# Will this change to a Trainium2 kernel pass its check?

The kernel runs 3 model parts in a row (pe, gru, lumina) on the 8 cores of one Trainium2 chip. It is written with Tile and Bass and kept as a source tree under src/, which a build step joins into one file. The check builds it, runs it in the instruction-level simulator with the race detector on, and compares the outputs with a reference. The source before the change passes.

## The change

~~~diff
--- a/src/common/banks.py
+++ b/src/common/banks.py
@@ -9,11 +9,13 @@
     ("max", (0, 1, 2, 3), "qkv", "att", ("tile", "q", "k")),
     ("score", (4, 5), "att", "att", ()),
     ("out", (6, 7), "att", "att", ()),
-    ("own", (2, 3), "wo", "wo", ()),
-    ("wo", (0, 1, 2, 3), "wo", "wo", ("own",)),
+    ("own", (2, 3), "att", "att", ("max",)),
+    ("wo", (0, 1, 2, 3), "wo", "wo", ()),
+    ("norm_b", (0, 1), "wo", "wo", ("wo",)),
+    ("wo_b", (6,), "wo", "wo", ()),
     ("norm", (4, 5), "wo", "wo", ()),
     ("mod", (7,), "wo", "up", ()),
-    ("warm_wo", (6,), "wo", "wo", ()),
+    ("warm_wo", (3,), "wo", "wo", ("wo",)),
     ("up", (0, 1, 2, 3, 6, 7, 4, 5), "up", "up", ("mod",)),
     ("down", (0, 1, 2, 3), "down", "down", ()),
     ("rows0", (4, 7), "gru_out", "gru_out", ()),
--- a/src/common/norm.py
+++ b/src/common/norm.py
@@ -16,7 +16,13 @@
     k.act.after(k.act, m)
     m = k.act.mark(nc.scalar.activation(out=rstd, in_=ln, func=ACT.Exp, scale=-0.5))
     return m
-def feature_norm(k, x, x_mark, parts, c, sq, ln, rstd, chunks, n, width, eps, banks, out, gain, bias, idle=None):
+def finish(steps):
+    while True:
+        try:
+            next(steps)
+        except StopIteration as end:
+            return end.value
+def feature_norm(k, x, x_mark, parts, c, sq, ln, rstd, chunks, n, width, eps, banks, out, gain, bias):
     nc, sb = k.nc, k.sb
     total = sums(k, parts, banks[0], n)
     mean = sb.bank(banks[0])[:, 0:n].unsqueeze(1).broadcast_to([P, chunks, n])
@@ -27,16 +33,13 @@
         centred[a] = k.dve.mark(
             nc.vector.scalar_tensor_tensor(out=c[:, a:b], in0=mean[:, a:b], scalar=-1.0 / width, in1=x[:, a:b], op0=ALU.mult, op1=ALU.add)
         )
-    if idle:
-        idle(0)
-    for a, b in ((0, half), (half, chunks)):
         k.act.after(k.dve, centred[a])
         m = k.act.mark(nc.scalar.activation(out=sq[:, a:b], in_=c[:, a:b], func=ACT.Square))
         squares += [(sq[:, i], k.act, m) for i in range(a, b)]
+    yield
     total = sums(k, squares, banks[1], n)
-    if idle:
-        idle(1)
     m = root(k, banks[1], n, total, width, eps, ln, rstd)
+    yield
     k.dve.after(k.act, m)
     k.dve.after(k.dve, centred[half])
     scaled = [k.dve.mark(nc.vector.tensor_mul(c[:, a:b], c[:, a:b], rstd.unsqueeze(1).broadcast_to([P, half, n]))) for a, b in ((0, half), (half, chunks))]
@@ -47,22 +50,23 @@
             last = affine(k, line, out[:, i], c[:, i], gain(i), bias(i))
         marks.append((line, last))
     return marks
-def short_norm(k, x_mark, x, xb, c, sq, ln, rstd, chunks, n, width, eps, banks, out, gain, bias, idle, follow):
+def short_norm(k, x_mark, x, xb, c, sq, ln, rstd, chunks, n, width, eps, banks, out, gain, bias, follow):
     nc, sb, half = k.nc, k.sb, chunks // 2
     wide = lambda column: column.unsqueeze(2).broadcast_to([P, column.shape[1], n])
     row = lambda ap, count=chunks: ap.unsqueeze(1).broadcast_to([P, count, n])
     total = sums(k, [(xb[:, i], k.dve, x_mark - 1) for i in range(chunks)], banks[0], n)
-    idle(0)
     k.dve.after(k.pe, total)
     k.dve.after(k.dve, x_mark)
     centred = k.dve.chain(nc.vector.scalar_tensor_tensor(out=c, in0=row(sb.bank(banks[0])[:, 0:n]), scalar=-1.0 / width, in1=x, op0=ALU.mult, op1=ALU.add))
     k.act.after(k.dve, centred)
     squared = k.act.mark(nc.scalar.activation(out=sq, in_=c, func=ACT.Square))
+    yield
     total = sums(k, [(sq[:, i], k.act, squared) for i in range(chunks)], banks[1], n)
-    idle(1)
     m = root(k, banks[1], n, total, width, eps, ln, rstd)
     k.dve.after(k.act, squared)
-    k.dve.chain(nc.vector.tensor_mul(c, c, wide(gain)))
+    gained = k.dve.mark(nc.vector.tensor_mul(c, c, wide(gain)))
+    yield
+    k.dve.after(k.dve, gained)
     k.dve.after(k.act, m)
     for i, part in enumerate((slice(0, half), slice(half, chunks))):
         k.dve.chain(nc.vector.tensor_mul(c[:, part], c[:, part], row(rstd, half)))
--- a/src/gru/layer.py
+++ b/src/gru/layer.py
@@ -6,7 +6,7 @@
     up = k.up_done
     for items, mark in ((load.input_weights(k), up[0]), (load.recurrent_weights(k), up[3]), (between, up[7]), (load.output_weights(k), up[7])):
         for key, out, in_ in items:
-            k.stream.push(key, out, in_, [(k.pe, mark)])
+            k.stream.push(key, out, in_, [(k.pe, mark), (k.dve, k.x2_moved)])
 def small_loads(k, free):
     batch = Batch(k.tc, "gru_small")
     for line, mark in free:
--- a/src/lumina/load.py
+++ b/src/lumina/load.py
@@ -9,9 +9,8 @@
     w, sb = k.ins["lumina_w_o"], k.sb
     return [("l_w_o0", sb.l_w_o[:, 0], w[0:128, :]), ("l_w_o1", sb.l_w_o[0:64, 1], w[128:192, :])]
 def mod_weights(k):
-    sb, src = k.sb, rows(k, "lumina_w_mod")
-    parts = ((sb.l_w_mod1, 768, 256), (sb.l_w_mod0, 0, 640), (sb.l_w_mod2, 640, 128), (sb.l_w_mod3, 1024, 128))
-    return [(f"l_mod{i}", dst[:, :, :], src[:, :, at : at + n]) for i, (dst, at, n) in enumerate(parts)]
+    src = rows(k, "lumina_w_mod")
+    return [(f"l_mod{i}", k.sb.l_w_mod[:, 4 * i : 4 * i + 4], src[:, 4 * i : 4 * i + 4]) for i in range(3)]
 def mlp_weights(k):
     sb, out = k.sb, []
     for key, dst, name in (("l_gate", sb.l_w_gate, "lumina_w_gate"), ("l_up", sb.l_w_up, "lumina_w_up")):
--- a/src/lumina/mod.py
+++ b/src/lumina/mod.py
@@ -16,13 +16,11 @@
     return k.pool.mark(nc.gpsimd.tensor_scalar_mul(sb.l_silu[:, :], sb.l_c0[:, :], 0.5))
 def chunk(k, j, silu):
     nc, sb = k.nc, k.sb
-    w, key, at = {5: (sb.l_w_mod2, "l_mod2", 0), 6: (sb.l_w_mod1, "l_mod0", 0), 7: (sb.l_w_mod1, "l_mod0", 1), 8: (sb.l_w_mod3, "l_mod3", 0)}.get(
-        j, (sb.l_w_mod0, "l_mod1", j)
-    )
     k.pe.after(k.pool, silu)
-    k.stream.wait(k.pe, key)
+    for i in range(3):
+        k.stream.wait(k.pe, f"l_mod{i}")
     for c in range(KC):
-        inst = nc.tensor.matmul(sb.bank(BANK)[:, j : j + 1], lhsT=w[:, c, at * P : (at + 1) * P], rhs=sb.l_silu[:, c : c + 1], start=(c == 0), stop=(c == KC - 1))
+        inst = nc.tensor.matmul(sb.bank(BANK)[:, j : j + 1], lhsT=sb.l_w_mod[:, c, j * P : (j + 1) * P], rhs=sb.l_silu[:, c : c + 1], start=(c == 0), stop=(c == KC - 1))
     return inst
 def columns(k, silu, blocks):
     for j in blocks:
--- a/src/lumina/output.py
+++ b/src/lumina/output.py
@@ -35,9 +35,13 @@
         chunks = slice(6 * half, 6 * half + 6)
         k.pool.after(k.dve, mark)
         k.x.gather(f"h2{'ab'[half]}", sb.l_h2all[:, :, chunks].rearrange("p r c t -> p r (c t)"), sb.l_h2[:, chunks].rearrange("p c t -> p (c t)"), (k.pool, "att1"))
-    norm.short_norm(
+    steps = norm.short_norm(
         k, x2_mark, sb.l_x2[:, :, :], sb.l_x2b[:, :, :], sb.l_c[:, :, :], sb.l_sq2[:, :, :], sb.l_rstd[:, 1], sb.l_rstd[:, 0], KC, OWN, WIDTH,
-        consts.eps(k, EPS), BANKS_NORM, sb.l_h2[:, :, :], sb.l_g2[:, :], mod.vector(k, SHIFT_M, 0, KC), lambda i: warm(k, BANK_SPARE, (4, 8)[i]), gather,
+        consts.eps(k, EPS), BANKS_NORM, sb.l_h2[:, :, :], sb.l_g2[:, :], mod.vector(k, SHIFT_M, 0, KC), gather,
     )
+    for count in (4, 8):
+        next(steps)
+        warm(k, BANK_SPARE, count)
+    norm.finish(steps)
     return x2_mark
 
--- a/src/lumina/plan.py
+++ b/src/lumina/plan.py
@@ -6,10 +6,7 @@
 ROWS = (
     ("l_w_qkv", W0, (P, 12, 576), BF, "down", "l_qkv"),
     ("l_w_o", W0 + 13824, (P, 2, 1536), BF, "down", "l_wo"),
-    ("l_w_mod0", A0 + 29184, (P, 12, 640), BF, "wo", "wo"),
-    ("l_w_mod3", A0 + 44544, (P, 12, 128), BF, "wo", "wo"),
-    ("l_w_mod1", 4096, (P, 12, 256), BF, "att", "wo"),
-    ("l_w_mod2", A0 + 20736, (P, 12, 128), BF, "wo", "wo"),
+    ("l_w_mod", W_DN + 32768, (P, 12, 1152), BF, "att", "wo"),
     ("l_w_gate", W0 + 47616, (P, 12, 512), BF, "gru", "l_ff"),
     ("l_w_up", W0 + 59904, (P, 12, 512), BF, "gru", "l_ff"),
     ("l_w_down", W0 + 72192, (P, 4, 1536), BF, "gru", "l_down"),
--- a/src/main.py
+++ b/src/main.py
@@ -17,7 +17,7 @@
         self.pool, self.sp = Line(tc, nc.gpsimd, "pool"), Line(tc, nc.sync, "sp")
         self.stream, self.x = Stream(tc, self.sp), Exchange(tc, nc)
         self.up_done, self.wo_done, self.down_done, self.cols, self.mod, self.norms, self.send_free = {}, 0, 0, 0, 0, None, 0
-        self.gains = 0
+        self.gains = self.x2_moved = 0
         self.sb = Arena(tc.nc, [*consts.ROWS, *vectors.ROWS, *pe_plan.ROWS, *gru_plan.ROWS, *lumina_plan.ROWS])
         consts.name_matrices(self.sb)
 def input_shard_spec():
--- a/src/pe/attention.py
+++ b/src/pe/attention.py
@@ -83,7 +83,7 @@
     k.pe.after(k.pool, p.blank)
     k.pe.after(k.act, n.copied[TILES - 1])
     return State(k)
-def run(k, p, s):
+def run(k, p, s, after_maxes):
     for i in (1, 2):
         p.turns[i, 1].hold(k.pe)
     for which in range(2):
@@ -104,6 +104,8 @@
             p.late[i]()
         while maxes and len(maxes) > beside - (i + 1) * beside / (len(units) - SPARE):
             maxes.pop(0)()
+            if not maxes:
+                after_maxes()
         if 2 <= i < len(units) + 2:
             job, t, tiles = units[i - 2]
             k.pe.after(k.dve, p.values[2])
--- a/src/pe/layer.py
+++ b/src/pe/layer.py
@@ -32,29 +32,23 @@
     k.pe.after(k.act, projected.tables)
     k.cols = vectors.turn(k, loads.late, project.BANK_SPARE)
     silu = mod.condition(k, (k.pool, k.cols))
-    attention.run(k, projected, s)
+    x_marks = []
+    attention.run(k, projected, s, lambda: x_marks.append(output.own_transposed(k, loads.own, s.max_ring.read[s.max_ring.count - 1])))
     k.sp.after(k.pe, projected.last)
     k.sp.after(k.pe, projected.turns[2, 0].turned)
     k.sp.after(k.dve, projected.turns[2, 0].raw)
     load.own_rows(k, loads.own)
-    for key, out, in_ in (*load.down_weights(k)[4:], *lumina_load.mod_weights(k)[:1]):
+    for key, out, in_ in lumina_load.mod_weights(k):
         k.stream.push(key, out, in_)
-    mod_loads = lumina_load.mod_weights(k)
-    k.x.departed(k.sp, k.x.sent)
-    for (key, out, in_), free in zip(mod_loads[1:3], ((k.pe, s.weighed[2, 1, 9]), (k.dve, s.divided[2, 1]))):
-        k.stream.push(key, out, in_, [free])
-    x_mark = output.own_transposed(k, loads.own, (s.max_ring.read[s.max_ring.count - 1],) * 2)
-    k.stream.push(*mod_loads[3], [(k.dve, x_mark)])
-    warm(k, attention.BANKS_SCORE[1], 7)
-    def idle(i):
-        if i == 0:
-            k.pe.after(k.dve, s.divided[2, 1])
-            mod.columns(k, silu, (6, 7))
-            warm(k, banks.of("warm_wo"), 4)
-        else:
-            k.mod = mod.columns(k, silu, (0, 1, 2, 3, 4, 5, 8))
-            warm(k, banks.of("warm_wo"), 4)
-    h2 = output.run(k, x_mark, s, idle)
+    for h in range(2):
+        k.pe.after(k.dve, s.divided[2, h])
+    def columns(*blocks):
+        def call():
+            k.mod = mod.columns(k, silu, blocks)
+        return call
+    h2 = output.run(k, x_marks[0], (columns(0, 1, 2), columns(3, 4, 5), columns(6, 7, 8)))
+    for key, out, in_ in load.down_weights(k)[4:]:
+        k.stream.push(key, out, in_, [(k.pe, k.mod)])
     tables.use(k, tables.GELU)
     act, x2_mark = mlp.up(k, h2, (mod.BANK, mod.send(k, k.mod, h2)))
     tables.use(k, tables.GATES)
--- a/src/pe/mlp.py
+++ b/src/pe/mlp.py
@@ -23,7 +23,8 @@
             k.up_done[j // 4] = k.pe.n
     bias = sb.v_bdls[:, :].unsqueeze(2).broadcast_to([P, KC, OWN])
     k.dve.after(*ready[-1])
-    return act, k.dve.mark(nc.vector.tensor_tensor(out=sb.pe_x2[:, :, :], in0=sb.pe_x2[:, :, :], in1=bias, op=ALU.add))
+    k.x2_moved = k.dve.mark(nc.vector.tensor_tensor(out=sb.pe_x2[:, :, :], in0=sb.pe_x2e[:, :, :], in1=bias, op=ALU.add))
+    return act, k.x2_moved
 def down(k, act, x2_mark, follow):
     nc, sb = k.nc, k.sb
     y = {}
--- a/src/pe/output.py
+++ b/src/pe/output.py
@@ -1,49 +1,78 @@
 from src.common import banks, consts, norm, vectors
 from src.common.names import ALU, P
 from src.pe.config import EPS, KC, OWN, WIDTH
-BANKS, BANKS_OWN, BANKS_NORM = banks.of("wo"), banks.of("own"), banks.of("norm")
+BANKS, BANK_B, BANKS_OWN, BANKS_NORM, BANKS_NORM_B = (banks.of(name) for name in ("wo", "wo_b", "own", "norm", "norm_b"))
+A, B = slice(0, P), slice(P, OWN)
 def own_transposed(k, batch, free):
     nc, sb = k.nc, k.sb
     batch.done(k.pe)
+    k.pe.after(*free)
     for half in range(2):
         ps = sb.bank_bf(BANKS_OWN[half])[:, 0 : 4 * OWN].rearrange("p (k t) -> p k t", k=4)
-        k.pe.after(*free[half])
         for i in range(4):
             c = 4 * half + i
             nc.tensor.transpose(ps[:, i, 0:P], sb.pe_xo[:, 0, c * P : (c + 1) * P], sb.k_ident[:, :])
             inst = nc.tensor.transpose(ps[:, i, P:OWN], sb.pe_xo[0:32, 1, c * P : (c + 1) * P], sb.k_ident[0:32, 0:32])
         k.dve.after(k.pe, k.pe.mark(inst))
-        mark = k.dve.mark(nc.vector.tensor_copy(sb.pe_xT[:, 4 * half : 4 * half + 4], ps))
+        rows, bias = slice(4 * half, 4 * half + 4), sb.v_bols[:, 4 * half : 4 * half + 4].unsqueeze(2).broadcast_to([P, 4, OWN])
+        k.dve.after(k.pool, k.cols)
+        mark = k.dve.mark(nc.vector.tensor_tensor(out=sb.pe_x2e[:, rows], in0=ps, in1=bias, op=ALU.add))
     return mark
-def run(k, x_mark, attention, idle):
+def first_tokens(k, x_mark):
     nc, sb = k.nc, k.sb
-    bias = sb.v_bols[:, :].unsqueeze(2).broadcast_to([P, KC, OWN])
-    k.dve.after(k.dve, x_mark)
-    k.dve.after(k.pool, k.cols)
-    for h in range(2):
-        k.dve.after(k.pe, attention.weighed[2, h, 9])
-    added = k.dve.mark(nc.vector.tensor_tensor(out=sb.pe_x2[:, :, :], in0=sb.pe_xT[:, :, :], in1=bias, op=ALU.add))
-    for j in range(3):
+    for j in range(2):
         k.x.arrived(k.pe, f"mix{j}")
     for i in range(2):
         k.stream.wait(k.pe, f"w_o{i}")
     k.pe.after(k.dve, x_mark)
+    k.dve.after(k.dve, x_mark)
     read, parts = {}, []
     for m in range(KC):
-        ps = sb.bank(BANKS[m % 4])[:, 0:OWN]
+        ps = sb.bank(BANKS[m % 4])[:, 0:P]
         k.pe.after(k.dve, read.get(m - 4))
         for r in range(KC):
-            inst = nc.tensor.matmul(ps, lhsT=sb.w_o[:, r, m * P : (m + 1) * P], rhs=sb.pe_mixall[:, r], start=(r == 0), stop=(r == KC - 1))
+            inst = nc.tensor.matmul(ps, lhsT=sb.w_o[:, r, m * P : (m + 1) * P], rhs=sb.pe_mixall[:, r, A], start=(r == 0), stop=(r == KC - 1))
         k.dve.after(k.pe, k.pe.mark(inst))
-        k.dve.after(k.dve, added)
-        read[m] = k.dve.mark(
-            nc.vector.scalar_tensor_tensor(out=sb.pe_x2[:, m], in0=ps, scalar=vectors.col(k, "pe_ls_a", m), in1=sb.pe_x2[:, m], op0=ALU.mult, op1=ALU.add)
-        )
+        x = sb.pe_x2e[:, m, A]
+        read[m] = k.dve.mark(nc.vector.scalar_tensor_tensor(out=x, in0=ps, scalar=vectors.col(k, "pe_ls_a", m), in1=x, op0=ALU.mult, op1=ALU.add))
         k.act.after(k.dve, read[m])
-        parts.append((sb.pe_x2b[:, m], k.act, k.act.mark(nc.scalar.copy(sb.pe_x2b[:, m], sb.pe_x2[:, m]))))
-    k.wo_done = k.pe.n
-    return norm.feature_norm(
-        k, sb.pe_x2[:, :, :], read[KC - 1], parts, sb.pe_c[:, :, :], sb.pe_sq[:, :, :], sb.pe_rstd[:, 1], sb.pe_rstd[:, 0], KC, OWN, WIDTH,
-        consts.eps(k, EPS), BANKS_NORM, sb.pe_h2[:, :, :], lambda i: vectors.col(k, "pe_g_m", i), lambda i: vectors.col(k, "pe_b_m", i), idle,
+        parts.append((sb.pe_x2b[:, m, A], k.act, k.act.mark(nc.scalar.copy(sb.pe_x2b[:, m, A], x))))
+    return read[KC - 1], parts
+def last_tokens(k):
+    nc, sb = k.nc, k.sb
+    k.x.arrived(k.pe, "mix2")
+    n = OWN - P
+    ps = sb.bank(BANK_B)[:, 0 : KC * n].rearrange("p (m t) -> p m t", t=n)
+    for m in range(KC):
+        for r in range(KC):
+            w = sb.w_o[:, r, m * P : (m + 1) * P]
+            inst = nc.tensor.matmul(ps[:, m], lhsT=w, rhs=sb.pe_mixall[:, r, B], start=m + r == 0, stop=r == KC - 1, skip_group_check=True)
+    k.wo_done = k.pe.mark(inst)
+    k.dve.after(k.pe, k.wo_done)
+    x, t, scale = sb.pe_x2e[:, :, B], sb.pe_cb[:, :, :], vectors.col(k, "pe_ls_a", 0, KC).unsqueeze(2).broadcast_to([P, KC, n])
+    k.dve.chain(nc.vector.tensor_mul(t, ps, scale))
+    k.dve.mark(nc.vector.tensor_add(sb.pe_x2b[:, :, B], t, x))
+    return k.dve.mark(nc.vector.tensor_add(x, t, x))
+def run(k, x_mark, beside):
+    sb, eps = k.sb, consts.eps(k, EPS)
+    mark, parts = first_tokens(k, x_mark)
+    first = norm.feature_norm(
+        k, sb.pe_x2e[:, :, A], mark, parts, sb.pe_c[:, :, :], sb.pe_sq[:, :, A], sb.pe_rstd[:, 1, A], sb.pe_rstd[:, 0, A], KC, P, WIDTH,
+        eps, BANKS_NORM, sb.pe_h2[:, :, A], lambda i: vectors.col(k, "pe_g_m", i), lambda i: vectors.col(k, "pe_b_m", i),
     )
+    next(first)
+    beside[0]()
+    mark, ready = last_tokens(k), []
+    next(first)
+    last = norm.short_norm(
+        k, mark, sb.pe_x2e[:, :, B], sb.pe_x2b[:, :, B], sb.pe_cb[:, :, :], sb.pe_sq[:, :, B], sb.pe_rstd[:, 1, B], sb.pe_rstd[:, 0, B], KC, OWN - P,
+        WIDTH, eps, BANKS_NORM_B, sb.pe_h2[:, :, B], vectors.col(k, "pe_g_m", 0, KC), vectors.col(k, "pe_b_m", 0, KC), lambda i, m: ready.append((k.dve, m)),
+    )
+    next(last)
+    beside[1]()
+    next(last)
+    marks = norm.finish(first)
+    beside[2]()
+    norm.finish(last)
+    return [marks[0], marks[1], ready[-1]]
 
--- a/src/pe/plan.py
+++ b/src/pe/plan.py
@@ -7,7 +7,7 @@
     ("w_o", W_O, (P, 8, 1024), BF, "start", "wo"),
     ("w_up", W_UP, (P, 8, 8, 512), BF, "start", "up"),
     ("w_dn", W_DN, (P, DN_HEAD, 1024), BF, "start", "down"),
-    ("w_dn_tail", W_DN + DN_HEAD * 2048, (P, 32 - DN_HEAD, 1024), BF, "att", "down"),
+    ("w_dn_tail", W_DN + DN_HEAD * 2048, (P, 32 - DN_HEAD, 1024), BF, "up", "down"),
     ("pe_x", X_TILES, (P, 10, 1024), BF, "start", "qkv"),
     ("pe_hT", A0, (P, 8, 1280), BF, "start", "qkv"),
     ("pe_hn", W_DN + 32768, (P, 4, 1024), BF, "start", "qkv"),
@@ -32,10 +32,11 @@
     ("pe_rl", A0 + 22720, (P, 512), F32, "att", "att"),
     ("pe_mix", A0 + 24768, (P, 8, 160), BF, "att", "wo"),
     ("pe_xo", A0 + 44544, (P, 2, 1024), BF, "att", "att"),
-    ("pe_xT", A0 + 52224, (P, 8, 160), BF, "att", "wo"),
-    ("pe_x2", A0, (P, 8, 160), F32, "wo", "down"),
+    ("pe_x2e", W_QKV, (P, 8, 160), F32, "att", "up"),
+    ("pe_x2", A0, (P, 8, 160), F32, "up", "down"),
     ("pe_x2b", A0 + 5120, (P, 8, 160), BF, "wo", "wo"),
-    ("pe_c", A0 + 7680, (P, 8, 160), F32, "wo", "wo"),
+    ("pe_c", A0 + 7680, (P, 8, 128), F32, "wo", "wo"),
+    ("pe_cb", A0 + 11776, (P, 8, 32), F32, "wo", "wo"),
     ("pe_sq", A0 + 12800, (P, 8, 160), BF, "wo", "wo"),
     ("pe_h2", A0 + 15360, (P, 8, 160), BF, "wo", "up"),
     ("pe_rstd", A0 + 17920, (P, 2, 160), F32, "wo", "wo"),
~~~

## Review

The diff moves l_w_mod to W_DN + 32768 and pe_x2e to W_QKV, and changes the phases of w_dn_tail. The plan hunk in src/pe/plan.py is the start: which tiles lie at W_DN, W_QKV and A0, and during which phases?

~~~text
$ cat -n src/pe/plan.py | sed -n '1,60p'
1	from src.common.names import BF, F32, P
2	W_QKV, W_O, W_UP, W_DN, A0 = 4096, 10240, 26624, 92160, 157696
3	X_TILES = W_DN + 45056
4	DN_HEAD = 16
5	ROWS = (
6	    ("w_qkv", W_QKV, (P, 3, 8, P), BF, "start", "qkv"),
7	    ("w_o", W_O, (P, 8, 1024), BF, "start", "wo"),
8	    ("w_up", W_UP, (P, 8, 8, 512), BF, "start", "up"),
9	    ("w_dn", W_DN, (P, DN_HEAD, 1024), BF, "start", "down"),
10	    ("w_dn_tail", W_DN + DN_HEAD * 2048, (P, 32 - DN_HEAD, 1024), BF, "att", "down"),
11	    ("pe_x", X_TILES, (P, 10, 1024), BF, "start", "qkv"),
12	    ("pe_hT", A0, (P, 8, 1280), BF, "start", "qkv"),
13	    ("pe_hn", W_DN + 32768, (P, 4, 1024), BF, "start", "qkv"),
14	    ("pe_qb", A0 + 20736, (P, 2, 2, 512), BF, "start", "qkv"),
15	    ("pe_t1", A0 + 26624, (P, 2, 512), BF, "start", "qkv"),
16	    ("pe_t2", W_DN + 40960, (P, 2, 512), BF, "start", "qkv"),
17	    ("pe_cvb", A0 + 28672, (P, P), F32, "start", "qkv"),
18	    ("pe_qa", A0 + 29184, (P, 2, 1280), BF, "start", "att"),
19	    ("pe_ka", A0 + 34304, (P, 2, 1280), BF, "start", "att"),
20	    ("pe_va", A0 + 39424, (P, 10, 256), BF, "start", "att"),
21	    ("pe_cosT", A0 + 44544, (P, 1280), BF, "start", "qkv"),
22	    ("pe_sinT", A0 + 47104, (P, 1280), BF, "start", "qkv"),
23	    ("pe_mixall", A0 + 49664, (P, 8, 160), BF, "start", "wo"),
24	    ("v_bqkv", A0 + 53504, (1, 3, P), BF, "start", "qkv"),
25	    ("pe_angn", A0 + 52224, (P, 2, 10, 32), BF, "start", "qkv"),
26	    ("pe_angx", W_DN + 43008, (P, 8, 2, 32, 2), BF, "start", "qkv"),
27	    ("pe_PT0", A0, (P, 10, 512), BF, "att", "att"),
28	    ("pe_PT1", A0 + 10240, (P, 10, 512), BF, "att", "att"),
29	    ("pe_m2", A0 + 20480, (P, 2, 4, 2), F32, "att", "att"),
30	    ("pe_m1", A0 + 20608, (P, 2, 4), BF, "att", "att"),
31	    ("pe_ln", A0 + 20672, (P, 512), F32, "att", "att"),
32	    ("pe_rl", A0 + 22720, (P, 512), F32, "att", "att"),
33	    ("pe_mix", A0 + 24768, (P, 8, 160), BF, "att", "wo"),
34	    ("pe_xo", A0 + 44544, (P, 2, 1024), BF, "att", "att"),
35	    ("pe_xT", A0 + 52224, (P, 8, 160), BF, "att", "wo"),
36	    ("pe_x2", A0, (P, 8, 160), F32, "wo", "down"),
37	    ("pe_x2b", A0 + 5120, (P, 8, 160), BF, "wo", "wo"),
38	    ("pe_c", A0 + 7680, (P, 8, 160), F32, "wo", "wo"),
39	    ("pe_sq", A0 + 12800, (P, 8, 160), BF, "wo", "wo"),
40	    ("pe_h2", A0 + 15360, (P, 8, 160), BF, "wo", "up"),
41	    ("pe_rstd", A0 + 17920, (P, 2, 160), F32, "wo", "wo"),
42	    ("pe_hid", A0 + 29184, (P, 32, 160), BF, "up", "down"),
43	    ("pe_y0", A0 + 19200, (P, 8, 160), BF, "down", "l_att"),
44	    ("pe_y0n", A0 + 21760, (P, 2, 1024), BF, "down", "l_qkv"),
45	)
~~~

The plan shows pe_x2e would fill 4096 to 9216 (8*160*4 = 5120 bytes) over w_qkv, and l_w_mod would start at pe_hn's offset W_DN + 32768. The diff now calls own_transposed inside attention.run, ahead of load.own_rows in the text of src/pe/layer.py. Where are own_rows, Batch, done and departed defined?

~~~text
$ grep -rnE 'own_rows|class Batch|class Stream|class Line|def done|def wait|def departed|def push|def after|loads\.own|own_transposed|class Exchange|Batch\(|tile_critical|no_gpsimd|priority' src
src/pe/output.py:5:def own_transposed(k, batch, free):
src/pe/layer.py:13:        self.early, self.late, self.consts, self.qkv = (Batch(tc, n) for n in ("early", "late", "consts", "qkv"))
src/pe/layer.py:14:        self.angles, self.own = Batch(tc, "angles"), Batch(tc, "own")
src/pe/layer.py:15:        self.x = [Batch(tc, f"x{t}") for t in range(TILES)]
src/pe/layer.py:39:    load.own_rows(k, loads.own)
src/pe/layer.py:46:    x_mark = output.own_transposed(k, loads.own, (s.max_ring.read[s.max_ring.count - 1],) * 2)
src/pe/load.py:14:def own_rows(k, batch):
src/gru/layer.py:11:    batch = Batch(k.tc, "gru_small")
src/common/sections.py:9:    with k.tc.tile_critical(name=name, done=done):
src/common/lines.py:1:class Line:
src/common/lines.py:15:    def after(self, line, value):
src/common/lines.py:19:class Batch:
src/common/lines.py:26:    def done(self, line):
src/common/stream.py:2:class Stream:
src/common/stream.py:8:    def push(self, key, out, in_, free=(), most=LANES):
src/common/stream.py:21:    def wait(self, line, key):
src/common/exchange.py:1:class Exchange:
src/common/exchange.py:23:    def departed(self, line, sent):
src/lumina/enter.py:32:    batch = Batch(k.tc, "l_angles")
~~~

The grep placed Batch.done at src/common/lines.py:26 and Batch at line 19; the body is not shown yet. Which count does done wait for: the one at the moment of the call, or a final one?

~~~text
$ cat -n src/common/lines.py | sed -n '1,40p'
1	class Line:
2	    def __init__(self, tc, engine, name):
3	        self.e, self.name = engine, name
4	        self.sem = tc.alloc_semaphore(f"line_{name}")
5	        self.n = 0
6	        self.seen = {}
7	    def mark(self, inst):
8	        inst.then_inc(self.sem, 1)
9	        self.n += 1
10	        return self.n
11	    def chain(self, inst):
12	        value = self.mark(inst)
13	        self.after(self, value)
14	        return value
15	    def after(self, line, value):
16	        if value and self.seen.get(line.name, 0) < value:
17	            self.e.wait_ge(line.sem, value)
18	            self.seen[line.name] = value
19	class Batch:
20	    def __init__(self, tc, name):
21	        self.name, self.sem, self.n = name, tc.alloc_semaphore(f"batch_{name}"), 0
22	    def load(self, engine, out, in_):
23	        engine.dma_start(out=out, in_=in_).then_inc(self.sem, 16)
24	        self.n += 16
25	        return self
26	    def done(self, line):
27	        if line.seen.get(self.name, 0) < self.n:
28	            line.e.wait_ge(self.sem, self.n)
29	            line.seen[self.name] = self.n
~~~

The same grep placed own_rows at src/pe/load.py:14 and its call at src/pe/layer.py:39. How many transfers does own_rows add to the batch, on which queue, and into which tile?

~~~text
$ cat -n src/pe/load.py | sed -n '1,50p'
1	from concourse import bass
2	from src.pe.config import TILES
3	from src.pe.plan import DN_HEAD
4	def x_and_weights(k, tiles, weights):
5	    names = iter(enumerate(("pe_w_q", "pe_w_k", "pe_w_v")))
6	    for t in range(TILES):
7	        tiles[t].load(k.nc.sync, k.sb.pe_x[:, t], k.ins["pe_x"][t * 128 : (t + 1) * 128, :])
8	        if t in (1, 2, 3):
9	            i, name = next(names)
10	            weights.load(k.nc.sync, k.sb.w_qkv[:, i], k.ins[name][:, :].rearrange("(p k) n -> p k n", k=8))
11	def angles(k, batch):
12	    for i, name in enumerate(("pe_cos", "pe_sin")):
13	        batch.load(k.nc.sync, k.sb.pe_angn[:, i], k.ins[name][:, :].rearrange("(t p) d -> p t d", p=128))
14	def own_rows(k, batch):
15	    nc, sb = k.nc, k.sb
16	    x = k.ins["pe_x"][:, :].rearrange("(i c b) d -> c i b d", c=8, b=16)
17	    mine = x[bass.ds(k.pid, 1)]
18	    batch.load(nc.sync, sb.pe_xo[:, 0], mine[0:1, 0:8].squeeze(0))
19	    batch.load(nc.sync, sb.pe_xo[0:32, 1], mine[0:1, 8:10].squeeze(0))
20	def output_weights(k):
21	    src = k.ins["pe_w_o"][:, :].rearrange("(k p) n -> p k n", p=128)
22	    return [(f"w_o{i}", k.sb.w_o[:, 4 * i : 4 * i + 4], src[:, 4 * i : 4 * i + 4]) for i in range(2)]
23	def up_weights(k):
24	    src = k.ins["pe_w_up"][:, :].rearrange("(k p) (g n) -> p g k n", p=128, n=512)
25	    return [(f"w_up{g}", k.sb.w_up[:, g], src[:, g]) for g in range(8)]
26	def down_weights(k):
27	    src = k.ins["pe_w_down"][:, :].rearrange("(j p) n -> p j n", p=128)
28	    head = DN_HEAD // 4
29	    out = [(f"w_dn{g}", k.sb.w_dn[:, 4 * g : 4 * g + 4], src[:, 4 * g : 4 * g + 4]) for g in range(head)]
30	    for g in range(head, 8):
31	        at = 4 * g - DN_HEAD
32	        out.append((f"w_dn{g}", k.sb.w_dn_tail[:, at : at + 4], src[:, 4 * g : 4 * g + 4]))
33	    return out
~~~

Batch.done waits for the count at its call and skips the wait at n = 0 (lines.py:26-29); own_rows adds 2*16 = 32, two DMAs on nc.sync into pe_xo (load.py:18-19). If the hook runs first, Batch.done gives PE no wait. Hazards: pe_xo read, l_w_mod over pe_x and pe_hn, pe_x2e lifetime, banks 2, 3 and 6, sync queue order. What do layer.py's lines order?

~~~text
$ cat -n src/pe/layer.py | sed -n '8,66p'
8	from src.pe import attention, first, load, mlp, output, project
9	from src.pe.config import TILES
10	class Loads:
11	    def __init__(self, k):
12	        tc = k.tc
13	        self.early, self.late, self.consts, self.qkv = (Batch(tc, n) for n in ("early", "late", "consts", "qkv"))
14	        self.angles, self.own = Batch(tc, "angles"), Batch(tc, "own")
15	        self.x = [Batch(tc, f"x{t}") for t in range(TILES)]
16	def start(k):
17	    loads = Loads(k)
18	    load.x_and_weights(k, loads.x, loads.qkv)
19	    consts.load(k, loads.consts)
20	    tables.use(k, tables.GATES)
21	    vectors.load_early(k, loads.early)
22	    load.angles(k, loads.angles)
23	    vectors.load_late(k, loads.late)
24	    return loads
25	def run(k):
26	    nc, sb = k.nc, k.sb
27	    loads = start(k)
28	    loads.x[TILES - 1].done(k.sp)
29	    for key, out, in_ in (*load.output_weights(k), *load.up_weights(k), *load.down_weights(k)[:4]):
30	        k.stream.push(key, out, in_)
31	    projected, s = first.run(k, loads)
32	    k.pe.after(k.act, projected.tables)
33	    k.cols = vectors.turn(k, loads.late, project.BANK_SPARE)
34	    silu = mod.condition(k, (k.pool, k.cols))
35	    attention.run(k, projected, s)
36	    k.sp.after(k.pe, projected.last)
37	    k.sp.after(k.pe, projected.turns[2, 0].turned)
38	    k.sp.after(k.dve, projected.turns[2, 0].raw)
39	    load.own_rows(k, loads.own)
40	    for key, out, in_ in (*load.down_weights(k)[4:], *lumina_load.mod_weights(k)[:1]):
41	        k.stream.push(key, out, in_)
42	    mod_loads = lumina_load.mod_weights(k)
43	    k.x.departed(k.sp, k.x.sent)
44	    for (key, out, in_), free in zip(mod_loads[1:3], ((k.pe, s.weighed[2, 1, 9]), (k.dve, s.divided[2, 1]))):
45	        k.stream.push(key, out, in_, [free])
46	    x_mark = output.own_transposed(k, loads.own, (s.max_ring.read[s.max_ring.count - 1],) * 2)
47	    k.stream.push(*mod_loads[3], [(k.dve, x_mark)])
48	    warm(k, attention.BANKS_SCORE[1], 7)
49	    def idle(i):
50	        if i == 0:
51	            k.pe.after(k.dve, s.divided[2, 1])
52	            mod.columns(k, silu, (6, 7))
53	            warm(k, banks.of("warm_wo"), 4)
54	        else:
55	            k.mod = mod.columns(k, silu, (0, 1, 2, 3, 4, 5, 8))
56	            warm(k, banks.of("warm_wo"), 4)
57	    h2 = output.run(k, x_mark, s, idle)
58	    tables.use(k, tables.GELU)
59	    act, x2_mark = mlp.up(k, h2, (mod.BANK, mod.send(k, k.mod, h2)))
60	    tables.use(k, tables.GATES)
61	    for line in (k.act, k.dve):
62	        k.x.departed(line, k.x.sent)
63	    gru_layer.prefetch(k, lumina_load.projection_weights(k))
64	    lumina_layer.prefetch_early(k)
65	    k.gains = mod.gains(k)
66	    entry = gru_layer.Entry(k, gru_layer.small_loads(k, [(k.pe, k.wo_done)]))
~~~

Hazard one turns on when the hook in attention.run fires, and the diff puts it in the maxes loop near line 107 of src/pe/attention.py. Does anything there make PE wait on the sync queue?

~~~text
$ cat -n src/pe/attention.py | sed -n '60,139p'
60	        s.weighed[j, h, u] = softmax.value_unit(k, sb.bank(BANKS_OUT[h])[:, 0:n], sb.pe_va[:, u, h * P : h * P + P], probs[:, u, 0:n], s.scored[job, t], u == 0, u == TILES - 1)
61	def invert(k, s, job):
62	    sb, (j, h) = k.sb, job
63	    n = CHUNKS[j][3]
64	    mine, sums = softmax.halves(h == 1)
65	    k.act.after(k.pe, s.weighed[j, h, TILES - 1])
66	    k.act.after(k.dve, s.divided.get((j - 1, h)))
67	    k.act.chain(softmax.log(k, sb.pe_ln[mine, 0:n], sb.bank(BANKS_OUT[h])[sums, 0:n]))
68	    s.inverse[job] = k.act.mark(softmax.inverse(k, sb.pe_rl[mine, 0:n], sb.pe_ln[mine, 0:n]))
69	def divide(k, s, job):
70	    sb, (j, h) = k.sb, job
71	    _, _, _, n, each, own = CHUNKS[j]
72	    mine = softmax.halves(h == 1)[0]
73	    src = sb.bank(BANKS_OUT[h])[mine, 0:n].rearrange("p (c w) -> p c w", w=each)
74	    rec = sb.pe_rl[mine, 0:n].rearrange("p (c w) -> p c w", w=each)
75	    k.dve.after(k.act, s.inverse[job])
76	    s.divided[job] = k.dve.mark(k.nc.vector.tensor_mul(sb.pe_mix[mine, :, own : own + each], src, rec))
77	    if h == 1:
78	        k.pool.after(k.dve, s.divided[job])
79	        k.x.scatter(f"mix{j}", sb.pe_mixall[:, :, own : own + each], sb.pe_mix[:, :, own : own + each])
80	def begin(k, p, n):
81	    for which in range(2):
82	        p.turns[0, which].hold(k.pe)
83	    k.pe.after(k.pool, p.blank)
84	    k.pe.after(k.act, n.copied[TILES - 1])
85	    return State(k)
86	def run(k, p, s):
87	    for i in (1, 2):
88	        p.turns[i, 1].hold(k.pe)
89	    for which in range(2):
90	        k.pe.after(k.act, p.raw[2, which])
91	    k.pe.after(*s.early_ring.read[s.early_ring.count - 1])
92	    tables.use(k, tables.ATTENTION)
93	    maxes = s.maxes
94	    units = [unit for job in JOBS for unit in units_of(job)]
95	    later = {}
96	    for call in p.beside:
97	        maxes.pop(0)()
98	        call()
99	    beside = len(maxes)
100	    for i in range(len(units) + 2 + LATER[-1]):
101	        if i < len(units):
102	            score(k, s, *units[i])
103	        if i in p.late:
104	            p.late[i]()
105	        while maxes and len(maxes) > beside - (i + 1) * beside / (len(units) - SPARE):
106	            maxes.pop(0)()
107	        if 2 <= i < len(units) + 2:
108	            job, t, tiles = units[i - 2]
109	            k.pe.after(k.dve, p.values[2])
110	            value(k, s, job, t, tiles)
111	            if t + tiles == TILES:
112	                later[i + LATER[0]] = lambda job=job: invert(k, s, job)
113	                later[i + LATER[1]] = lambda job=job: divide(k, s, job)
114	        if i in later:
115	            later[i]()
116	    return s
~~~

layer.py:35 runs attention.run ahead of own_rows at line 39, and the changed loop at attention.py:105-106 calls the hook inside attention.run, so the batch count is still 0; those lines put no sync wait on PE. What does the simulator report for such a read: a race, or a read of an unwritten or foreign tensor?

~~~text
$ grep -rnE '[Rr]ace.?(detect|cond|check)|uninit|unwritten|stale|garbage|never written|not been written|detect_race|poison' lib/concourse
(library or docs, not printed)
~~~

The other side is in the kernel: how the Arena places pe_xo in src and whether its phase 'att' and the phase 'qkv' of pe_cosT turn into separate tensors for the bytes at A0 + 44544. Which lines of src define Arena, bank and the phase handling?

~~~text
$ grep -rnE 'class Arena|def bank|def bank_bf|PHASES|alloc_sbuf|alloc_psum|critical|overlap|raise |assert |address|tensor_at|def section|sections\.' src
src/gru/steps.py:84:    assert not pieces
src/common/arena.py:16:class Arena:
src/common/arena.py:20:            assert a[1] % 32 == 0 and FIRST + a[1] + row_bytes(a[2], a[3]) <= END, a
src/common/arena.py:22:                assert not clash(a, b), (a, b)
src/common/arena.py:25:            self._whole[name] = nc.alloc_sbuf_tensor_at(name, list(shape), dtype, offset=FIRST + at)
src/common/arena.py:27:        self._psum = nc.alloc_psum_tensor("psum_banks", [P, 8 * BANK], F32)
src/common/arena.py:31:    def bank(self, first, count=1):
src/common/arena.py:33:    def bank_bf(self, first, count=1):
src/common/sections.py:9:    with k.tc.tile_critical(name=name, done=done):
src/common/banks.py:56:            assert not meet or other in rows[i][4], (other, name)
src/common/vectors.py:30:    assert i + count <= rows
src/build.py:87:            assert isinstance(n.ctx, ast.Load) and n.lineno == n.end_lineno, f"{at}: not supported"
~~~

The library grep listed bass.py:1412 (race detection on by default) and hw_specs.py:777-779 on drains, but no rule for classes; arena.py:25 shows fixed-offset tensors and line 22 a clash assertion, still unread. What do the docs say the simulator reports when an unordered read precedes, or follows, the write?

~~~text
$ grep -rnE 'race detect|data race|[Rr]aces|uninitiali[sz]ed|unwritten|another tensor|read before' docs
(library or docs, not printed)
~~~

The docs grep gave two leads: docs/SKILL.md:140 names concourse/bass_interp.py as the file of the default simulator, and memories/02-psum.md:206 describes bank conflicts; neither stated the class for unordered SBUF bytes. In bass_interp, which checks report an unordered read?

~~~text
$ grep -rnE '[Rr]ace[A-Z(]|class .*(Race|Error|Conflict|Uninit)|[Rr]ace condition|(other|another|different) (tensor|alloc)|[Uu]ninit|not written' lib/concourse/bass_interp.py
(library or docs, not printed)
~~~

The bass_interp grep showed a RaceCondition error class for workers. arena.py:22 asserts that rows do not clash, so placement is an open risk. Which rows outside names beginning with p live from a phase no later than up, and do any meet 4096 to 9216 or 124928 to 152576?

~~~text
$ grep -rnE '^ *\("[^p][a-z0-9_]*", .*, "(start|qkv|att|wo|up)", "' src
src/pe/plan.py:6:    ("w_qkv", W_QKV, (P, 3, 8, P), BF, "start", "qkv"),
src/pe/plan.py:7:    ("w_o", W_O, (P, 8, 1024), BF, "start", "wo"),
src/pe/plan.py:8:    ("w_up", W_UP, (P, 8, 8, 512), BF, "start", "up"),
src/pe/plan.py:9:    ("w_dn", W_DN, (P, DN_HEAD, 1024), BF, "start", "down"),
src/pe/plan.py:10:    ("w_dn_tail", W_DN + DN_HEAD * 2048, (P, 32 - DN_HEAD, 1024), BF, "att", "down"),
src/pe/plan.py:24:    ("v_bqkv", A0 + 53504, (1, 3, P), BF, "start", "qkv"),
src/common/banks.py:3:    ("tile", (0, 1), "start", "qkv", ()),
src/common/banks.py:4:    ("q", (2,), "start", "qkv", ()),
src/common/banks.py:5:    ("k", (3,), "start", "qkv", ()),
src/common/banks.py:7:    ("v", (6,), "start", "qkv", ()),
src/common/banks.py:8:    ("spare", (7,), "start", "qkv", ()),
src/common/banks.py:9:    ("max", (0, 1, 2, 3), "qkv", "att", ("tile", "q", "k")),
src/common/banks.py:10:    ("score", (4, 5), "att", "att", ()),
src/common/banks.py:11:    ("out", (6, 7), "att", "att", ()),
src/common/banks.py:12:    ("own", (2, 3), "wo", "wo", ()),
src/common/banks.py:13:    ("wo", (0, 1, 2, 3), "wo", "wo", ("own",)),
src/common/banks.py:14:    ("norm", (4, 5), "wo", "wo", ()),
src/common/banks.py:15:    ("mod", (7,), "wo", "up", ()),
src/common/banks.py:16:    ("warm_wo", (6,), "wo", "wo", ()),
src/common/banks.py:17:    ("up", (0, 1, 2, 3, 6, 7, 4, 5), "up", "up", ("mod",)),
src/common/consts.py:5:    ("k_mats", 0, (P, 4, P), BF, "start", "end"),
src/common/consts.py:6:    ("k_minus", 1024, (P, P), BF, "start", "end"),
src/common/consts.py:7:    ("k_neghalf", 3200, (P, 1), F32, "start", "end"),
src/common/consts.py:8:    ("k_eps", 3232, (P, 2), F32, "start", "end"),
src/common/consts.py:9:    ("k_32th", 3968, (P, 1), BF, "start", "end"),
src/common/vectors.py:16:    ("v_rows", 1792, (P, P), BF, "start", "att"),
src/common/vectors.py:17:    ("v_cols", 2048, (P, P), F32, "start", "end"),
src/common/vectors.py:18:    ("v_bols", 2560, (P, 8), F32, "start", "end"),
src/common/vectors.py:19:    ("v_bdls", 2592, (P, 8), F32, "start", "end"),
src/common/vectors.py:20:    ("v_ba", 2624, (P, 8), BF, "start", "end"),
src/common/vectors.py:21:    ("v_ga", 1536, (P, 8), BF, "start", "end"),
src/common/vectors.py:22:    ("v_gaf", 1568, (P, 8), F32, "start", "end"),
src/common/vectors.py:23:    ("v_cqk", 2656, (P, 2), F32, "start", "end"),
src/common/vectors.py:24:    ("v_st", 1600, (P, 3, 2, 6), F32, "start", "end"),
src/common/vectors.py:25:    ("v_mv", 1760, (P, 3, 2), F32, "start", "end"),
src/common/vectors.py:26:    ("v_rs", 3840, (P, 3), F32, "start", "end"),
src/lumina/plan.py:9:    ("l_w_mod0", A0 + 29184, (P, 12, 640), BF, "wo", "wo"),
src/lumina/plan.py:10:    ("l_w_mod3", A0 + 44544, (P, 12, 128), BF, "wo", "wo"),
src/lumina/plan.py:11:    ("l_w_mod1", 4096, (P, 12, 256), BF, "att", "wo"),
src/lumina/plan.py:12:    ("l_w_mod2", A0 + 20736, (P, 12, 128), BF, "wo", "wo"),
(50 lines in all)
~~~

The rows printed show w_qkv alone in 4096 to 9216 besides l_w_mod1, which the diff removes, but 10 of 50 lines were cut, so the clash assertion stays partly open. src/common/stream.py:2 holds Stream. What can stand ahead of own_rows on the sync queue, and does wait put any hold on PE that would cover pe_xo?

~~~text
$ cat -n src/common/stream.py | sed -n '1,40p'
1	LANES = 6
2	class Stream:
3	    def __init__(self, tc, sp):
4	        self.sp = sp
5	        self.sems = [tc.alloc_semaphore(f"stream_{i}") for i in range(LANES)]
6	        self.count = 0
7	        self.at = {}
8	    def push(self, key, out, in_, free=(), most=LANES):
9	        i, lane = self.count, self.count % LANES
10	        if i >= most:
11	            self.arrived(self.sp, i - most)
12	        for line, mark in free:
13	            self.sp.after(line, mark)
14	        self.sp.e.dma_start(out=out, in_=in_).then_inc(self.sems[lane], 16)
15	        self.at[key] = i
16	        self.count += 1
17	    def pieces(self, key, parts, free=(), most=LANES):
18	        for i, (out, in_) in enumerate(parts):
19	            self.push((key, i), out, in_, free, most)
20	        self.at[key] = self.count - 1, len(parts)
21	    def wait(self, line, key):
22	        last, count = self.at[key] if isinstance(self.at[key], tuple) else (self.at[key], 1)
23	        for i in range(max(last - count + 1, last - LANES + 1), last + 1):
24	            self.arrived(line, i)
25	    def arrived(self, line, i):
26	        lane, value = i % LANES, 16 * (i // LANES + 1)
27	        name = f"stream_{lane}"
28	        if line.seen.get(name, 0) < value:
29	            line.e.wait_ge(self.sems[lane], value)
30	            line.seen[name] = value
~~~

stream.py:10-14 put earlier loads ahead of own_rows on the sync queue, on six lane semaphores taken in turn; its wait does not touch the own batch. No printed line orders the hook's transposes on PE after own_rows. The clash assertion (cut rows) and the reader of the last max stay open. Does the check report the unordered pe_xo accesses as a race?

## Verdict

1. The change calls own_transposed from a hook inside attention.run (attention.py:105-106), while load.own_rows stays after it (layer.py:35, 39).
2. Before, own_rows stood at layer.py:39 and own_transposed at line 46, so Batch.done saw n = 2*16 = 32 (load.py:18-19, lines.py:22-29) and PE waited for both DMAs into pe_xo.
3. Now n is 0 at the hook. Batch.done compares 0 < 0 and emits no wait. The other wait, the last max read, says nothing of the DMAs. The sync waits at layer.py:36-38 stay below attention.run; they hold the sync queue for earlier PE and DVE marks and do not order the DMAs with the hook's transposes. PE reads pe_xo while the sync queue's DMAs write it: this likely fires and weighs most.
4. Sync order: 2+8+4 = 14 pushes precede own_rows (layer.py:29-30), with lane waits of stream.py:10-11; the landing time is unproved. If the transposes come first, they read bytes of pe_cosT or pe_sinT (plan.py:21-22).
5. l_w_mod, 124928 to 152576, lies over pe_hn, pe_t2, pe_angx and pe_x; its pushes keep the waits at layer.py:36-38 that w_dn_tail had. w_dn_tail then waits for k.mod. Whether those waits cover each old reader is open.
6. pe_x2e, 4096 to 9216, follows w_qkv; the GRU loads gain x2_moved. The cut rows leave the clash assertion open, and banks 2 and 3 against the last max reader are open; both weigh less.

Forecast: data race.

## The check

~~~text
tile_stack_pe_gru_lumina.py: 47 modules, 2131 lines
E   concourse.bass_interp.WorkerRaceCondition: Worker process crashed during simulation: 1 (exit code 1), 2 (exit code 1), 3 (exit code 1), 4 (exit code 1), 5 (exit code 1), 6 (exit code 1), 7 (exit code 1), 8 (exit code 1)
E   Worker 1 raised bass_rust.RaceCondition: Single-core race (core 0)
E   READ(timed_kernel/pe_xo_145) without proper synchronization with prior op WRITE(timed_kernel/pe_xo_145) that updates batch_own to 16, but this READ only waited on batch_own >= 0. The prior op is SDMA packets on HWDGE queue of SP (qSPDynamicHW) engines 0,1,2,3,4,5,6,7 (#44 on engine 0).
E   Prior Instruction I-1479 :  SP DMACopy out=[dt.bfloat16@timed_kernel/pe_xo_145_set:[[2048, 128], [1, 1], [1, 1024]], R64[SP_bcreg0_lo:SP_bcreg0_hi]] in=[dt.bfloat16@pe_x_set:R[SP_tmp_4932][[131072, 8], [1024, 16], [1, 1024]], R64[SP_bcreg0_lo:SP_bcreg0_hi]] queue=qSPDynamicHW mode=Copy oob_is_err=True cce_op=AluOpType.bypass single_packet=False ant_dge_precooked=False  update:S[batch_own]+=16 layer=timed_kernel
E   Current Instruction I-1356 :  PE Matmult wait:S[line_dve]>=98 out=[dt.bfloat16@psum_banks_set+2048:[[8192, 128], [1, 128]]] in=[dt.bfloat16@timed_kernel/k_mats_101_set:[[512, 128], [1, 128]], dt.bfloat16@timed_kernel/pe_xo_145_set:[[2048, 128], [1, 128]]] start_tensor_calc=True stop_tensor_calc=True is_transpose=True tile_size=(128, 128) tile_position=(0, 0)  layer=timed_kernel
E   Prior WRITE AP: PhysicalAccessPattern(ap=[[2048, 128], [1, 1], [1, 1024]], offset=0, dtype=dt.bfloat16, dynamic_ap_info=None, memref='timed_kernel/pe_xo_145', memsetref='timed_kernel/pe_xo_145_set', shape_register=None, bass_ap=None)
E   Current READ AP: PhysicalAccessPattern(ap=[[2048, 128], [1, 128]], offset=0, dtype=dt.bfloat16, dynamic_ap_info=None, memref='timed_kernel/pe_xo_145', memsetref='timed_kernel/pe_xo_145_set', shape_register=None, bass_ap=None)
E   Shadow view of prior WRITE:600
E   Shadow view of current READ:634
E   Prior Instruction Traceback:
E     File "test_sim_stack_pe_gru_lumina.py", line 1161, in test_tile_stack_pe_gru_lumina
E       _rtest()
E     File "test_sim_stack_pe_gru_lumina.py", line 867, in test_tile_stack_pe_gru_lumina
E       _ret = tile_stack_pe_gru_lumina_kernel(tc, ins, outs)
E     File "src/main.py:36, in tile_stack_pe_gru_lumina_kernel
E       schedule__run(k)
E     File "src/schedule.py:15, in schedule__run
E       schedule__stages(k)
E     File "src/schedule.py:21, in schedule__stages
E       y, entry, angles = pe_layer__run(k)
E     File "src/pe/layer.py:40, in pe_layer__run
E       pe_load__own_rows(k, loads.own)
E     File "src/pe/load.py:18, in pe_load__own_rows
E       batch.load(nc.sync, sb.pe_xo[:, 0], mine[0:1, 0:8].squeeze(0))
E     File "src/common/lines.py:23, in load
E       engine.dma_start(out=out, in_=in_).then_inc(self.sem, 16)
E   Current Instruction Traceback:
E     File "test_sim_stack_pe_gru_lumina.py", line 1161, in test_tile_stack_pe_gru_lumina
E       _rtest()
E     File "test_sim_stack_pe_gru_lumina.py", line 867, in test_tile_stack_pe_gru_lumina
E       _ret = tile_stack_pe_gru_lumina_kernel(tc, ins, outs)
E     File "src/main.py:36, in tile_stack_pe_gru_lumina_kernel
E       schedule__run(k)
E     File "src/schedule.py:15, in schedule__run
E       schedule__stages(k)
E     File "src/schedule.py:21, in schedule__stages
E       y, entry, angles = pe_layer__run(k)
E     File "src/pe/layer.py:36, in pe_layer__run
E       pe_attention__run(k, projected, s, lambda: x_marks.append(pe_output__own_transposed(k, loads.own, s.max_ring.read[s.max_ring.count - 1])))
E     File "src/pe/attention.py:108, in pe_attention__run
...
E     File "src/pe/output.py:14, in pe_output__own_transposed
E       nc.tensor.transpose(ps[:, i, 0:common_names__P], sb.pe_xo[:, 0, c * common_names__P : (c + 1) * common_names__P], sb.k_ident[:, :])
E   caused by RuntimeError: in instruction I-1356: OpDebugInfo(OpDebugInfoData { op_name: None, tensorizer_id: None, filename: Some("tile_stack_pe_gru_lumina.py"), lineno: Some(1875), bass_funcname: Some("pe_output__own_transposed"), kernel_name: Some("test_tile_stack_pe_gru_lumina:timed_kernel"), 
E   (The other workers' errors are in this exception's `raised`, and on stderr.)
1 failed
~~~

## Finding the cause

The run reported a race between the pe_xo DMA write, batch_own to 16, and the PE read with batch_own >= 0, as the zero count predicted. The remedy needs own_rows emitted before the hook's transposes. Where are turned, raw, late and projected.last set, so that the sync waits have their marks by then?

~~~text
$ grep -rnE 'turned|\.raw\b|\.late\b|late\[|\.last\b|p\.beside|beside =|SPARE\b|LATER\b' src/pe
src/pe/first.py:15:        self.angles, self.fold, self.marks, self.tables = rope.Tables(k.sb.pe_angx, project.BANK_SPARE), project.Fold(), {}, {}
src/pe/first.py:28:        norm.turn(self.k, self.n, t, banks.of("tile"), project.BANK_SPARE, IDLE.get(t, 0))
src/pe/first.py:77:    warm(k, project.BANK_SPARE, 3)
src/pe/first.py:134:        p.last = f.marks[2]
src/pe/first.py:138:        f.summed(2, 0, bank=project.BANK_SPARE)
src/pe/first.py:140:    p.beside = (none, none, none, value_product, none, lambda: f.values(2))
src/pe/first.py:141:    p.late = {0: queries}
src/pe/norm.py:7:        self.stats, self.roots, self.rows, self.turned, self.copied = {}, {}, {}, {}, {}
src/pe/norm.py:26:    k.dve.after(k.pe, s.turned.get(t - 4))
src/pe/norm.py:38:    s.turned[t] = k.pe.mark(inst)
src/pe/norm.py:41:    k.act.after(k.pe, s.turned[t])
src/pe/layer.py:13:        self.early, self.late, self.consts, self.qkv = (Batch(tc, n) for n in ("early", "late", "consts", "qkv"))
src/pe/layer.py:23:    vectors.load_late(k, loads.late)
src/pe/layer.py:33:    k.cols = vectors.turn(k, loads.late, project.BANK_SPARE)
src/pe/layer.py:37:    k.sp.after(k.pe, projected.last)
src/pe/layer.py:38:    k.sp.after(k.pe, projected.turns[2, 0].turned)
src/pe/layer.py:39:    k.sp.after(k.dve, projected.turns[2, 0].raw)
src/pe/mlp.py:60:        self.turned = k.pe.mark(inst)
src/pe/mlp.py:63:        k.act.after(k.pe, self.turned)
src/pe/project.py:4:BANK_Q, BANK_K, BANKS_TURN, BANK_V, BANK_SPARE = (banks.of(n) for n in ("q", "k", "pair", "v", "spare"))
src/pe/project.py:35:        self.raw, self.angled, self.turns, self.values = {}, {}, {}, {}
src/pe/project.py:40:    k.pe.after(k.act, s.raw.get((i - 1, which)))
src/pe/project.py:45:    s.raw[i, which] = k.act.mark(nc.scalar.activation(out=sb.pe_qb[:, i % 2, which, 0:n], in_=ps, func=ACT.Identity, bias=sb.v_cqk[:, which : which + 1], scale=1.0))
src/pe/project.py:62:        k, sb.pe_qb[:, i % 2, which, 0:n], (k.act, s.raw[i, which]), sb.pe_cosT[:, cols], sb.pe_sinT[:, cols],
src/pe/project.py:63:        sb.pe_t1[:, which, 0:n], sb.pe_t2[:, which, 0:n], before.turned if before else None,
src/pe/attention.py:7:SPARE = 9
src/pe/attention.py:9:LATER = (1, 3)
src/pe/attention.py:90:        k.pe.after(k.act, p.raw[2, which])
src/pe/attention.py:96:    for call in p.beside:
src/pe/attention.py:99:    beside = len(maxes)
src/pe/attention.py:100:    for i in range(len(units) + 2 + LATER[-1]):
src/pe/attention.py:103:        if i in p.late:
src/pe/attention.py:104:            p.late[i]()
src/pe/attention.py:105:        while maxes and len(maxes) > beside - (i + 1) * beside / (len(units) - SPARE):
src/pe/attention.py:114:                later[i + LATER[0]] = lambda job=job: invert(k, s, job)
src/pe/attention.py:115:                later[i + LATER[1]] = lambda job=job: divide(k, s, job)
~~~

The grep placed p.last at src/pe/first.py:134, p.late = {0: queries} at line 141, and the late call at attention.py:103-104, ahead of the maxes loop of the same pass. Which of the three marks used by the sync waits exist before the hook, and does queries set the others?

~~~text
$ cat -n src/pe/first.py | sed -n '84,143p'
84	    f.table(0)
85	    f.stats(7)
86	    f.spread(1, 0, 1)
87	    f.scale(6)
88	    f.turn(6)
89	    f.value_product(0, 0, 1)
90	    f.stats(8)
91	    f.spread(1, 2, 3)
92	    f.scale(7)
93	    f.turn(7)
94	    f.value_product(0, 2, 3)
95	    f.angled(0, 1)
96	    f.angled(0, 0)
97	    f.stats(9)
98	    f.scale(8)
99	    f.summed(0, 1)
100	    f.summed(0, 0, k.dve)
101	    f.table(1)
102	    f.spread(2, 0, 1, 2, 3)
103	    f.blank(8, 9)
104	    f.ready(1)
105	    f.product(1, 1)
106	    f.turn(8)
107	    f.scale(9)
108	    f.turn(9)
109	    f.angled(1, 1)
110	    f.product(1, 0)
111	    s = attention.begin(k, f.p, f.n)
112	    s.early(k, 2)
113	    f.summed(1, 1)
114	    f.table(2)
115	    f.ready(2)
116	    f.product(2, 1)
117	    f.angled(1, 0)
118	    s.early(k, 2)
119	    f.values(0)
120	    f.summed(1, 0)
121	    f.product(2, 0)
122	    f.angled(2, 1)
123	    s.early(k, 1)
124	    f.summed(2, 1)
125	    s.early(k, 1)
126	    f.value_product(1, 0, 1)
127	    s.early(k, 2)
128	    f.value_product(1, 2, 3)
129	    f.values(1)
130	    p = f.p
131	    k.norms, p.tables = f.n, f.tables[2]
132	    def value_product():
133	        f.value_product(2, 0, 1)
134	        p.last = f.marks[2]
135	    def queries():
136	        f.angled(2, 0)
137	        k.pe.after(k.pool, k.cols)
138	        f.summed(2, 0, bank=project.BANK_SPARE)
139	    none = lambda: None
140	    p.beside = (none, none, none, value_product, none, lambda: f.values(2))
141	    p.late = {0: queries}
142	    return p, s
~~~

project.py:45 sets s.raw, while the wait at layer.py:39 names projected.turns[2, 0].raw, so a second class holds turned and raw. Which lines of src define the turn object and set its turned and raw marks, and where is it created or held for index 2?

~~~text
$ grep -rnE 'turns\[|self\.raw|self\.turned|def hold|def queries|\.turned =|class Turn|class State|max_ring|early_ring|class Ring|\.read\[' src
src/pe/first.py:135:    def queries():
src/pe/norm.py:7:        self.stats, self.roots, self.rows, self.turned, self.copied = {}, {}, {}, {}, {}
src/pe/layer.py:36:    attention.run(k, projected, s, lambda: x_marks.append(output.own_transposed(k, loads.own, s.max_ring.read[s.max_ring.count - 1])))
src/pe/layer.py:38:    k.sp.after(k.pe, projected.turns[2, 0].turned)
src/pe/layer.py:39:    k.sp.after(k.dve, projected.turns[2, 0].raw)
src/pe/mlp.py:60:        self.turned = k.pe.mark(inst)
src/pe/mlp.py:63:        k.act.after(k.pe, self.turned)
src/pe/project.py:35:        self.raw, self.angled, self.turns, self.values = {}, {}, {}, {}
src/pe/project.py:73:    s.turns[i, which] = rope.add(k, s.angled[i, which], bank, n, sb.pe_t1[:, which, 0:n], sb.pe_t2[:, which, 0:n], outs)
src/pe/attention.py:10:class State:
src/pe/attention.py:12:        self.max_ring, self.score_ring = softmax.Pass(BANKS_MAX), softmax.Pass(BANKS_SCORE)
src/pe/attention.py:13:        self.early_ring = softmax.Pass(BANKS_EARLY)
src/pe/attention.py:17:            first, second, finish = max_units(k, self, job, self.early_ring if i < EARLY else self.max_ring)
src/pe/attention.py:34:        softmax.max_unit(k, (ring, s.max_ring)[i], sb.pe_qa[:, h, t0 + t * P : t0 + (t + 1) * P], sb.pe_ka[:, h], k0, width, sb.pe_m2[:, h, t, i : i + 1])
src/pe/attention.py:36:            k.dve.after(*s.max_ring.read[s.max_ring.count - 1])
src/pe/attention.py:39:        s.rows[job] = softmax.max_rows(k, m, marks[0], tiles, s.max_ring, sb.pe_qa[64:65, h, t0 : t0 + n], k.dve)
src/pe/attention.py:82:        p.turns[0, which].hold(k.pe)
src/pe/attention.py:88:        p.turns[i, 1].hold(k.pe)
src/pe/attention.py:91:    k.pe.after(*s.early_ring.read[s.early_ring.count - 1])
src/gru/state.py:47:    g.read[s] = k.dve.chain(minus_new(k, sb.g_nu[:, :]))
src/common/rope.py:4:        self.wide, self.bank, self.turned, self.copied = wide, bank, 0, 0
src/common/rope.py:7:        k.pool.after(k.pe, self.turned)
src/common/rope.py:23:        self.turned = k.pe.mark(inst)
src/common/rope.py:24:        k.act.after(k.pe, self.turned)
src/common/rope.py:29:class Turn:
src/common/rope.py:31:        self.raw, self.turned, self.read = raw, turned, read
src/common/rope.py:32:    def hold(self, line):
src/common/softmax.py:9:            k.pe.after(*self.read[u - len(self.banks)])
src/common/softmax.py:20:    ring.read[u] = (k.dve, k.dve.mark(nc.vector.reduce_max(out=out, in_=ps[:, 0:n], axis=AXIS.X)))
src/common/softmax.py:31:    ring.read[u] = (copier, copier.mark(copy(q_row, ps)))
src/common/softmax.py:32:    return ring.read[u][1]
src/common/softmax.py:42:    ring.read[u] = (k.act, k.act.mark(nc.scalar.activation(out=probs, in_=ps, func=ACT.Exp, scale=scale)))
src/common/softmax.py:43:    return ring.read[u][1]
src/lumina/project.py:66:    turns[0] = turn(k, 0, marks[0])
src/lumina/project.py:69:        turns[i] = turn(k, i, marks[i])
src/lumina/attention.py:9:    turns[2].hold(k.pe)
~~~

value_product sets p.last (first.py:134) in p.beside, and queries calls f.summed(2, 0) at i = 0, which likely sets turns[2, 0] (project.py:73); both precede the maxes loop. Beyond the cause, run now returns three marks as h2: how does mlp.up use each of them?

~~~text
$ cat -n src/pe/mlp.py | sed -n '1,30p'
1	from src.common import banks, vectors
2	from src.common.names import ACT, ALU, P
3	from src.pe.config import HIDDEN, KC, OWN
4	from src.pe.plan import DN_HEAD
5	HC = HIDDEN // P
6	BANKS, BANKS_DOWN, BANKS_ROWS = banks.of("up"), banks.of("down"), banks.of("rows0")
7	def up(k, ready, busy):
8	    nc, sb = k.nc, k.sb
9	    act = {}
10	    for line, mark in ready:
11	        k.pe.after(line, mark)
12	    for j in range(HC):
13	        ps = sb.bank(BANKS[j % 8])[:, 0:OWN]
14	        if j % 4 == 0:
15	            k.stream.wait(k.pe, f"w_up{j // 4}")
16	        k.pe.after(k.act, act.get(j - 8))
17	        k.pe.after(k.dve, busy[1] if BANKS[j % 8] == busy[0] else None)
18	        for c in range(KC):
19	            inst = nc.tensor.matmul(ps, lhsT=sb.w_up[:, j // 4, c, (j % 4) * P : (j % 4 + 1) * P], rhs=sb.pe_h2[:, c], start=(c == 0), stop=(c == KC - 1))
20	        k.act.after(k.pe, k.pe.mark(inst))
21	        act[j] = k.act.mark(nc.scalar.activation(out=sb.pe_hid[:, j], in_=ps, func=ACT.Gelu_apprx_tanh, bias=vectors.col(k, "pe_b_up", j), scale=1.0))
22	        if j % 4 == 3:
23	            k.up_done[j // 4] = k.pe.n
24	    bias = sb.v_bdls[:, :].unsqueeze(2).broadcast_to([P, KC, OWN])
25	    k.dve.after(*ready[-1])
26	    k.x2_moved = k.dve.mark(nc.vector.tensor_tensor(out=sb.pe_x2[:, :, :], in0=sb.pe_x2e[:, :, :], in1=bias, op=ALU.add))
27	    return act, k.x2_moved
28	def down(k, act, x2_mark, follow):
29	    nc, sb = k.nc, k.sb
30	    y = {}
~~~

The other use of h2 is mod.send(k, k.mod, h2) in src/pe/layer.py. Which marks of h2 does src/lumina/mod.py wait for, and what does columns return for k.mod, on which w_dn_tail's pushes wait?

~~~text
$ cat -n src/lumina/mod.py | sed -n '1,60p'
1	from src.common import banks, vectors
2	from src.common.names import ACT, P
3	from src.lumina.config import GAIN_A, GAIN_M, KC, SHIFT_A
4	BANK = banks.of("mod")
5	def vector(k, which, c=0, count=1):
6	    at = KC * which + c
7	    return k.sb.l_mod[:, :, :].rearrange("p r j -> p (r j)")[:, at : at + count]
8	def condition(k, cols):
9	    nc, sb = k.nc, k.sb
10	    cond = vectors.col(k, "lumina_cond", 0, KC)
11	    k.act.after(*cols)
12	    k.pool.after(*cols)
13	    k.pool.after(k.act, k.act.mark(nc.scalar.activation(out=sb.l_th[:, :], in_=cond, func=ACT.Tanh, scale=0.5)))
14	    k.pool.chain(nc.gpsimd.tensor_mul(sb.l_c0[:, :], sb.l_th[:, :], cond))
15	    k.pool.chain(nc.gpsimd.tensor_add(sb.l_c0[:, :], sb.l_c0[:, :], cond))
16	    return k.pool.mark(nc.gpsimd.tensor_scalar_mul(sb.l_silu[:, :], sb.l_c0[:, :], 0.5))
17	def chunk(k, j, silu):
18	    nc, sb = k.nc, k.sb
19	    k.pe.after(k.pool, silu)
20	    for i in range(3):
21	        k.stream.wait(k.pe, f"l_mod{i}")
22	    for c in range(KC):
23	        inst = nc.tensor.matmul(sb.bank(BANK)[:, j : j + 1], lhsT=sb.l_w_mod[:, c, j * P : (j + 1) * P], rhs=sb.l_silu[:, c : c + 1], start=(c == 0), stop=(c == KC - 1))
24	    return inst
25	def columns(k, silu, blocks):
26	    for j in blocks:
27	        inst = chunk(k, j, silu)
28	    return k.pe.mark(inst)
29	def send(k, mark, past):
30	    for line, m in past:
31	        k.pool.after(line, m)
32	    nc, sb = k.nc, k.sb
33	    k.dve.after(k.pe, mark)
34	    k.pool.after(k.dve, read := k.dve.mark(nc.vector.tensor_add(sb.l_modown[:, :], sb.bank(BANK)[:, 0:9], vectors.col(k, "lumina_b_mod", 0, 9))))
35	    k.x.gather("mod", sb.l_mod[:, :, :], sb.l_modown[:, :])
36	    return read
37	def gains(k):
38	    nc, sb = k.nc, k.sb
39	    k.x.arrived(k.dve, "mod")
40	    nc.vector.tensor_copy(sb.l_sh[:, :], vector(k, SHIFT_A, 0, KC))
41	    nc.vector.tensor_scalar_add(sb.l_g1[:, :], vector(k, GAIN_A, 0, KC), 1.0)
42	    return k.dve.mark(nc.vector.tensor_scalar_add(sb.l_g2[:, :], vector(k, GAIN_M, 0, KC), 1.0))
~~~

The turn object's class is at src/common/rope.py:29 and add is called from project.py:73. Are turned and raw plain marks set when the turn is made, so that both exist once queries has run?

~~~text
$ cat -n src/common/rope.py | sed -n '27,70p'
27	            self.copied = k.act.mark(nc.scalar.copy(out, cols.rearrange("p (t c b) -> p t c b", c=8, b=16)))
28	        return self.copied
29	class Turn:
30	    def __init__(self, raw, turned, read):
31	        self.raw, self.turned, self.read = raw, turned, read
32	    def hold(self, line):
33	        for pair in self.read:
34	            line.after(*pair)
35	def products(k, raw, raw_mark, cos, sin, t1, t2, free):
36	    k.dve.after(*raw_mark)
37	    k.dve.after(k.pe, free)
38	    k.nc.vector.tensor_mul(t1, raw, cos)
39	    return k.dve.mark(k.nc.vector.tensor_mul(t2, raw, sin))
40	def add(k, mark, bank, n, t1, t2, outs):
41	    nc, sb = k.nc, k.sb
42	    ps = sb.bank(bank)[:, 0:n]
43	    k.pe.after(k.dve, mark)
44	    nc.tensor.matmul(ps, lhsT=sb.k_ident[:, :], rhs=t1, start=True, stop=False)
45	    turned = k.pe.mark(nc.tensor.matmul(ps, lhsT=sb.k_turn[:, :], rhs=t2, start=False, stop=True))
46	    read = []
47	    for rows, dst, line in outs:
48	        line.after(k.pe, turned)
49	        read.append((line, line.mark((nc.scalar.copy if line is k.act else nc.vector.tensor_copy)(dst, ps[rows]))))
50	    return Turn(mark, turned, read)
~~~

The failing call stack names layer.py:36 and 40 as the two ends, in the changed file. What are the exact changed lines of src/pe/layer.py from the attention call to the mod weights, for a patch that moves the sync waits and own_rows?

~~~text
$ cat -n src/pe/layer.py | sed -n '26,62p'
26	    nc, sb = k.nc, k.sb
27	    loads = start(k)
28	    loads.x[TILES - 1].done(k.sp)
29	    for key, out, in_ in (*load.output_weights(k), *load.up_weights(k), *load.down_weights(k)[:4]):
30	        k.stream.push(key, out, in_)
31	    projected, s = first.run(k, loads)
32	    k.pe.after(k.act, projected.tables)
33	    k.cols = vectors.turn(k, loads.late, project.BANK_SPARE)
34	    silu = mod.condition(k, (k.pool, k.cols))
35	    x_marks = []
36	    attention.run(k, projected, s, lambda: x_marks.append(output.own_transposed(k, loads.own, s.max_ring.read[s.max_ring.count - 1])))
37	    k.sp.after(k.pe, projected.last)
38	    k.sp.after(k.pe, projected.turns[2, 0].turned)
39	    k.sp.after(k.dve, projected.turns[2, 0].raw)
40	    load.own_rows(k, loads.own)
41	    for key, out, in_ in lumina_load.mod_weights(k):
42	        k.stream.push(key, out, in_)
43	    for h in range(2):
44	        k.pe.after(k.dve, s.divided[2, h])
45	    def columns(*blocks):
46	        def call():
47	            k.mod = mod.columns(k, silu, blocks)
48	        return call
49	    h2 = output.run(k, x_marks[0], (columns(0, 1, 2), columns(3, 4, 5), columns(6, 7, 8)))
50	    for key, out, in_ in load.down_weights(k)[4:]:
51	        k.stream.push(key, out, in_, [(k.pe, k.mod)])
52	    tables.use(k, tables.GELU)
53	    act, x2_mark = mlp.up(k, h2, (mod.BANK, mod.send(k, k.mod, h2)))
54	    tables.use(k, tables.GATES)
55	    for line in (k.act, k.dve):
56	        k.x.departed(line, k.x.sent)
57	    gru_layer.prefetch(k, lumina_load.projection_weights(k))
58	    lumina_layer.prefetch_early(k)
59	    k.gains = mod.gains(k)
60	    entry = gru_layer.Entry(k, gru_layer.small_loads(k, [(k.pe, k.wo_done)]))
61	    angles = lumina_layer.Angles(k)
62	    return mlp.down(k, act, x2_mark, entry.chunk), entry, angles
~~~

Turn holds raw and turned as plain marks (rope.py:29-31, 50), so both exist when add returns; mlp.up waits for each of the three h2 marks (mlp.py:10-11), and columns returns a PE mark (mod.py:28). The patch puts the sync waits and own_rows into the hook ahead of own_transposed. Does PE then wait for batch_own, and does the check pass?

The race detector names the PE transpose in own_transposed (output.py:14), which waited on batch_own >= 0, against the pe_xo DMA from load.py:18 that raises batch_own to 16. The change runs own_transposed from the hook passed at layer.py:36, inside attention.run, while own_rows stays below it at layer.py:40. Batch.done (lines.py:26-29) takes the count at its call; it is 0 there, 0 < 0 is false and no wait is emitted. own_rows must be emitted first, which raises the count to 2*16 = 32. It cannot precede attention.run, since p.last is set by value_product (first.py:134) and turns[2, 0] likely by queries (first.py:138), both called in attention.run ahead of the hook. The hook is therefore the place for the waits and the loads.

~~~diff
--- a/src/pe/layer.py
+++ b/src/pe/layer.py
@@ -33,11 +33,13 @@
     k.cols = vectors.turn(k, loads.late, project.BANK_SPARE)
     silu = mod.condition(k, (k.pool, k.cols))
     x_marks = []
-    attention.run(k, projected, s, lambda: x_marks.append(output.own_transposed(k, loads.own, s.max_ring.read[s.max_ring.count - 1])))
-    k.sp.after(k.pe, projected.last)
-    k.sp.after(k.pe, projected.turns[2, 0].turned)
-    k.sp.after(k.dve, projected.turns[2, 0].raw)
-    load.own_rows(k, loads.own)
+    def after_maxes():
+        k.sp.after(k.pe, projected.last)
+        k.sp.after(k.pe, projected.turns[2, 0].turned)
+        k.sp.after(k.dve, projected.turns[2, 0].raw)
+        load.own_rows(k, loads.own)
+        x_marks.append(output.own_transposed(k, loads.own, s.max_ring.read[s.max_ring.count - 1]))
+    attention.run(k, projected, s, after_maxes)
     for key, out, in_ in lumina_load.mod_weights(k):
         k.stream.push(key, out, in_)
     for h in range(2):
~~~

The pe_xo race should go: PE waits for batch_own >= 32 before the transposes. The sync queue waits for earlier PE and DVE marks, so no cycle is likely. The check likely passes; a second hazard in the moved tiles, such as a load over pe_x2e, is the remaining doubt.

~~~text
tile_stack_pe_gru_lumina.py: 47 modules, 2133 lines
Relative error of output 0 in the simulator: 2.944e-03
Relative error of output 1 in the simulator: 4.073e-03
Relative error of output 2 in the simulator: 4.555e-03
1 passed
~~~

## Why

The changed src/pe/layer.py passes attention.run a hook that calls own_transposed, while load.own_rows still stands after attention.run. Batch.done in src/common/lines.py takes the batch's count when it is called; at the hook that count was 0, so it emitted no wait on batch_own for PE. The run raised RaceCondition: the PE transpose read pe_xo with no more than batch_own >= 0 waited for on that semaphore, against the SP-queue DMA from src/pe/load.py line 18 that updates batch_own to 16. The one edit moved the three sync waits and own_rows into the hook, ahead of own_transposed, and that run passed. To carry away: with own_rows called before own_transposed, as in the source before the change and in the version that passed, the check passed; with the two calls reversed it reported the race on pe_xo.

Read before the verdict: src/pe/plan.py:1-60, src/common/lines.py:1-40, src/pe/load.py:1-50, src/pe/layer.py:8-66, src/pe/attention.py:60-139, src/common/stream.py:1-40.
